# Will this change to a Trainium2 kernel pass its check?

The kernel runs 3 model parts in a row (pythia, phi, minicpm) on the 8 cores of one Trainium2 chip. It is written with Tile and Bass and kept as a source tree under src/, which a build step joins into one file. The check builds it, runs it in the instruction-level simulator with the race detector on, and compares the outputs with a reference. The source before the change passes.

## The change

~~~diff
--- a/src/minicpm/config.py
+++ b/src/minicpm/config.py
@@ -29,7 +29,7 @@
 ROW_END = ROW_SIN + 32
 WARM = dict(
     THIN2=(2, 1), THIN4=(4, 1), THIN6=(6, 1),
-    TAIL=(3, 1), BEFORE_FETCH=(5, 8), MIX=(2, 8), X2=(0, 24), ACTIVATION=(2, 4), SHARES=(0, 6),
+    TAIL=(3, 1), MIX=(2, 3), X2=(0, 24), ACTIVATION=(2, 4), SHARES=(0, 6),
 )
 def input_shard_spec():
     return {
--- a/src/minicpm/mix.py
+++ b/src/minicpm/mix.py
@@ -48,10 +48,10 @@
             env.mm(out[h][0 : cols.shape[1], n, :], cols, env.s4[:], start=n == 0)
     copy(env.dve, env.x2s[0:31, 0:10], out[0][0:31])
     copy(env.act, env.x2s[0:31, 10:20], out[1][0:31])
-def run(env, behind_mix):
+def run(env, sums, leave, behind_mix):
     apply_w_uv(env)
-    warm_bank(env, *WARM["BEFORE_FETCH"])
     behind_mix(send_mix(env))
+    sums([env.whole("sums_before", i)[:, 0:NL] for i in range(2)])
     clear_gate_slots(env)
     load_tables(env, "silu")
     warm_bank(env, *WARM["MIX"])
@@ -60,6 +60,7 @@
     apply_w_o(env)
     transpose_x2(env)
     send_x2(env)
+    leave()
     residual(env)
     warm_bank(env, *WARM["X2"])
 
--- a/src/minicpm/plan.py
+++ b/src/minicpm/plan.py
@@ -28,11 +28,9 @@
     hold(FRONT, SCORES, F32, mask=[B, CORES], cm=[B, KV], sm=[B, ROT], m7=[B, 2]),
     hold(FRONT, FFN, ones=[P, P], s4=[P, B]),
     hold(GIVEN, FFN, gmt=[P, KT_D]),
-    hold(CACHE, FFN, F32, mhalf=[P, BL]),
-    hold(CACHE, FRONT, sqjunk=[B, D], xt=[P, KT_D, B]),
-    hold(CACHE, FRONT, F32, ssum=[B, 1], ra=[B, 1], rab=[B, HQ]),
-    hold(FRONT, FRONT, wukt=[HE, HL, 2, P], qt=[HQ, HL * B]),
-    hold(FRONT, FRONT, F32, rat=[HQ, B]),
+    hold(FRONT, FFN, F32, mhalf=[P, BL]),
+    hold(FRONT, FRONT, xt=[P, KT_D, B], wukt=[HE, HL, 2, P], qt=[HQ, HL * B]),
+    hold(FRONT, FRONT, F32, ssum=[B, 1], ra=[B, 1], rab=[B, HQ], rat=[HQ, B]),
     hold(FRONT, SCORES, qsend=[B, HL * ROW], kvsend=[B, KV]),
     hold(FRONT, SCORES, qe=[P, 2, BL, 64], qr=[P, BL, 64]),
     hold(GIVEN, SCORES, qrecv=[B, HL * ROW], kvrecv=[B, KV]),
@@ -54,14 +52,13 @@
     hold(FFN, FFN, F32, gz=[P, 224], r2=[P, 1]),
     hold(FFN, FFN, h2t=[P, KT_D, B], sq2=[P, KT_D, B], sqs=[P, B], hid=[P, 224], hidt=[P, KT_F, B], hidr=[REM, B]),
     hold(FFN, FFN, psend=[P, CORES, NB], fin=[P, NB]),
-    banks(CACHE, CACHE, x_turned=(3, 4)),
-    banks(FRONT, FRONT, q=6, vectors=5, rms=7, latent=2, w_uk_turned=(3, 4)),
-    banks(FRONT, FRONT, absorbed=(0, 1), rotated=7, sums_before=(2, 1)),
+    banks(FRONT, FRONT, x_turned=(0, 1), q=6, vectors=5, rms=7, latent=2, w_uk_turned=(3, 4)),
+    banks(FRONT, FRONT, absorbed=(0, 1), rotated=7),
     banks(SCORES, SCORES, rope_turned=(0, 5), early_turned=(2, 3, 4, 5, 0, 1, 2, 3), lat_turned=(4, 5, 6, 7)),
     banks(SCORES, SCORES, newest=(6, 7), newest_turned=7, newest_scores=7, q_turned=(4, 0, 1)),
     banks(SCORES, CONTEXT, scores0=(0, 1, 2, 3), scores1=(4, 5, 6, 7)),
     banks(CONTEXT, CONTEXT, weights0=(0, 1, 2, 3), weights1=(1, 3, 4, 5, 1, 3), context=(0, 2), spread=(2, 6)),
-    banks(MIX, MIX, mixed=(0, 1, 2), mix_turned=(7, 0, 1, 3, 4), w_o=(2, 6), x2_turned=(3, 4)),
+    banks(MIX, MIX, mixed=(0, 1, 2), sums_before=(3, 4), mix_turned=(7, 0, 1, 3, 4), w_o=(2, 6), x2_turned=(3, 4)),
     banks(MIX, FFN, gate_up=5, out=6),
     banks(FFN, FFN, squares=7, hid_turned=(0, 1, 3, 4), shares=(2, 7, 0)),
 ]
--- a/src/minicpm/queries.py
+++ b/src/minicpm/queries.py
@@ -1,9 +1,9 @@
-from src.common.base import ACT, ALU, AX, BF16, F32, P
+from src.common.base import ACT, ALU, AX, F32, P
 from src.common.evacuate import copy
 from src.common.norm import inverse_root, row_squares
 from src.common.vectors import row_to_all_by_pe
 from src.minicpm.config import (
-    B, BL, C, CORES, D, EPS, H, HE, HL, HQ, KT_D, KV, NL, ROT, ROW, ROW_COS, ROW_END, ROW_GC, ROW_SIN, WQ_CHUNKS,
+    B, BL, C, CORES, D, EPS, H, HE, HL, HQ, KT_D, KV, ROT, ROW, ROW_COS, ROW_END, ROW_GC, ROW_SIN, WQ_CHUNKS,
 )
 from src.minicpm.exchanges import send_new_latent, send_queries
 def constants(env):
@@ -11,6 +11,7 @@
     env.pool.memset(env.qe[:], 0.0)
     env.pool.memset(env.cm[:], 1.0)
     env.dve.memset(env.ones[:], 1.0)
+    env.dve.memset(env.mhalf[:], -0.5)
 def query_padding(env):
     for tile, (a, b) in zip(env.wq, WQ_CHUNKS):
         env.pool.memset(tile[:, (b - a) * HL * HQ :], 0.0)
@@ -53,14 +54,14 @@
         env.dve.tensor_reduce(env.s4[:], env.ident[:].rearrange("p (g b) -> p b g", g=4), AX.X, ALU.add)
 def transpose_x(env):
     for half in range(2):
-        out, tiles = env.bank("x_turned", [P, 10, B], BF16), slice(10 * half, 10 * half + 10)
+        out = env.whole16("x_turned", half)[:, 0 : 10 * B].rearrange("p (t b) -> p t b", b=B)
+        tiles = slice(10 * half, 10 * half + 10)
         for t in range(10):
             env.tr(out[:, t, :], env.x[:, 10 * half + t :: KT_D], env.ident[0:B, 0:B])
         gain = env.gat[:, tiles].unsqueeze(2).to_broadcast([P, 10, B])
-        env.dve.tensor_tensor(env.xt[:, tiles, :], out[:], gain, ALU.mult)
-def rms_of_x(env):
-    env.dve.memset(env.mhalf[:], -0.5)
-    row_squares(env, env.ssum[:], env.x[:], env.sqjunk[:])
+        env.dve.tensor_tensor(env.xt[:, tiles, :], out, gain, ALU.mult)
+def rms_of_x(env, junk):
+    row_squares(env, env.ssum[:], env.x[:], junk)
     inverse_root(env, env.ra[:], env.ssum[:], D, EPS, env.mhalf)
     copy(env.dve, env.rab[:], env.ra[:].to_broadcast([B, HQ]))
 def rms_to_columns(env):
@@ -102,12 +103,11 @@
         src = env.whole("absorbed", bank)[32 * g : 32 * g + 32, 0:C]
         copy(env.dve if bank == 0 else env.act, dst[:, h, 0:C], src)
     copy(env.act, dst[:, :, C:ROW], env.whole("rotated")[0:B, 0 : HL * ROT].rearrange("b (h r) -> b h r", r=ROT))
-def ahead(env):
+def run(env, junk):
     transpose_x(env)
-    rms_of_x(env)
-def run(env, before):
+    transpose_w_uk(env)
+    rms_of_x(env, junk)
     project_queries(env, range(0, 10))
-    transpose_w_uk(env)
     rope_constants(env)
     rms_to_columns(env)
     project_new_latent(env)
@@ -117,7 +117,6 @@
     absorb_w_uk(env)
     new_latent_constants(env)
     arrived = send_queries(env)
-    before([env.whole("sums_before", i)[:, 0:NL] for i in range(2)])
     late_constants(env)
     return arrived
 
--- a/src/phi/down.py
+++ b/src/phi/down.py
@@ -81,16 +81,16 @@
 def finish(env, accs):
     for tt, acc in enumerate(accs):
         add_tile(env, tt, acc)
+def leave(env):
     for tt in range(TT):
         send_rows(env, tt)
-def run(env, hand_over, ahead):
+def run(env, hand_over):
     first_tile(env)
     partial = env.fresh("partial")
     second_tile(env, partial, *SHARED[0])
     sum_head(env)
     hand_over(env.head[:])
     second_tile(env, partial, *SHARED[1])
-    ahead()
     second_tile(env, partial, *SHARED[2])
     scatter_partial(env, "sum1", 1, partial)
 
--- a/src/phi/plan.py
+++ b/src/phi/plan.py
@@ -7,7 +7,7 @@
 FIRST, EARLY, LATE, UP, NORM, QK, V, DOWN = (
     "pythia.up", "pythia.down", "pythia.late", "phi.up", "phi.norm", "phi.qk", "phi.v", "phi.down",
 )
-TAIL, STORED = "minicpm.queries", "minicpm.context"
+FRONT, TAIL, STORED = "minicpm.queries", "minicpm.mix", "minicpm.ffn"
 def w_up(n0, n1):
     return dict(list(by_cut("wup", UP_CUTS, lambda n: [P, n, FL]).items())[n0:n1])
 PLAN = [
@@ -41,7 +41,7 @@
     hold(QK, V, F32, neg=[P, TT, HL], up_bias=[P, JT]),
     hold(QK, DOWN, F32, sums=[P, TT, HL]),
     hold(QK, DOWN, p0=[P, HL, P], p1=[P, HL, T], v=[P, TT, NL]),
-    hold(QK, DOWN, hid=[P, JT, T]),
+    hold(QK, FRONT, hid=[P, JT, T]),
     hold(QK, TAIL, **each("recv", [[P, N_CORES, CHUNKS, CW]] * TT)),
     hold(DOWN, DOWN, pT=[P, HL, 3 * P], mix=[P, TT, 3 * P], mixT0=[P, 3, P], mixT1=[P, 3, P]),
     hold(DOWN, DOWN, partial=[P, N_CORES, CHUNKS, CW]),
--- a/src/schedule.py
+++ b/src/schedule.py
@@ -11,6 +11,7 @@
 from src.minicpm import mix as minicpm_mix
 from src.minicpm import plan as minicpm_plan
 from src.minicpm import queries as minicpm_queries
+from src.minicpm.config import B
 from src.phi import down as phi_down
 from src.phi import exchanges as phi_exchanges
 from src.phi import loads as phi_loads
@@ -79,7 +80,7 @@
     phi_qkv.run_v(two)
     enter("phi.down")
     stream.run("minicpm_cache_loads", minicpm_loads.cache_loads(three))
-    phi_down.run(two, lambda rows: hand_to_minicpm(two, three, rows), lambda: minicpm_queries.ahead(three))
+    phi_down.run(two, lambda rows: hand_to_minicpm(two, three, rows))
     for rows in one.rows.values():
         rows.store(one)
 def hand_to_minicpm(two, three, rows):
@@ -90,7 +91,7 @@
     enter("minicpm.queries")
     three.by_hand()
     minicpm_queries.constants(three)
-    arrived = minicpm_queries.run(three, lambda accs: phi_down.finish(two, accs))
+    arrived = minicpm_queries.run(three, two.hid[0:B].rearrange("b j t -> b (j t)"))
     gate_up = minicpm_loads.gate_up(three)
     stream.run("minicpm_main_loads", minicpm_loads.w_o(three) + gate_up[:-1], arrived)
     enter("minicpm.scores")
@@ -99,7 +100,8 @@
     minicpm_attention.run_context(three)
     enter("minicpm.mix")
     last = gate_up[-1:] + minicpm_loads.down_loads(three)
-    minicpm_mix.run(three, lambda arrived: stream.run("minicpm_down_loads", last, arrived))
+    last_loads = lambda arrived: stream.run("minicpm_down_loads", last, arrived)
+    minicpm_mix.run(three, lambda accs: phi_down.finish(two, accs), lambda: phi_down.leave(two), last_loads)
     for rows in two.rows:
         rows.store(two)
     enter("minicpm.ffn")
~~~

## Review

The change moves phi's finish, which sums what arrived, from minicpm.queries to minicpm.mix and extends the lifetime of several tiles. In src/phi/down.py, what do first_tile, second_tile and add_tile read and write, and which tiles of phi must live until the moved calls?

~~~text
$ cat -n src/phi/down.py | sed -n '1,80p'
1	from src.common.evacuate import add, copy
2	from src.common.partials import EVERY, HALVES, add_up, chunk_of, sum_cores
3	from src.common.pipeline import copied
4	from src.common.vectors import add_to_residual
5	from src.common.weave import Woven
6	from src.phi.attention import mix_values, transpose_p, turn_mix
7	from src.phi.config import CHUNKS, CW, HEAD, JT, N_CORES, P, REST, SHARED, TT
8	from src.phi.exchanges import scatter_partial, send_rows
9	def hidden_products(env, acc, tt, c, j0, j1, slots=EVERY, **ends):
10	    tokens = slice(tt * P, (tt + 1) * P)
11	    for j in range(j0, j1):
12	        start, stop = ends.get("first") == j, ends.get("last") == j
13	        w = chunk_of(env.wdown[j][:], c, CHUNKS, slots)
14	        last = env.pe.matmul(acc, env.hid[:, j, tokens], w, start=start, stop=stop)
15	    return last
16	def mix_products(env, acc, tt, c, slots=EVERY, stop=False):
17	    for j in range(2):
18	        w = chunk_of(env.wo[j][:], c, CHUNKS, slots)
19	        last = env.pe.matmul(acc, env.mixT[tt][:, j, :], w, start=False, stop=stop and j == 1)
20	    return last
21	def rest_products(env, tt, accs, start):
22	    for n, (acc, c, slots) in enumerate(accs):
23	        rows = slice(n * REST, (n + 1) * REST)
24	        w = chunk_of(env.wo[2][rows, :], c, CHUNKS, slots)
25	        env.pe.matmul(acc, env.mixT[tt][rows, 2, :], w, start=start, stop=False)
26	def first_tile(env):
27	    acc = [env.bank("partial0", [P, N_CORES, CW]) for _ in range(CHUNKS)]
28	    steps = [(j, c) for j in range(JT) for c in range(CHUNKS)]
29	    mlp = Woven([lambda j=j, c=c: hidden_products(env, acc[c][:], 0, c, j, j + 1, first=0) for j, c in steps]).run
30	    mlp(8)
31	    transpose_p(env, 0)
32	    mlp(3)
33	    transpose_p(env, 1)
34	    mlp(4)
35	    mix_values(env, 0)
36	    mlp(2)
37	    mix_values(env, 1)
38	    prepare_residual(env)
39	    mlp(5)
40	    turn_mix(env, 0)
41	    mlp(4)
42	    turn_mix(env, 1)
43	    mlp()
44	    partial = env.fresh("partial")
45	    for c0, c1 in SHARED:
46	        rest_products(env, 0, [(acc[c][:], c, EVERY) for c in range(c0, c1)], start=False)
47	        for c in range(c0, c1):
48	            mix_products(env, acc[c][:], 0, c, stop=True)
49	            copy(env.act if c % 2 else env.dve, partial[:, :, c, :], acc[c][:])
50	    scatter_partial(env, "head", 0, partial, slice(0, HEAD))
51	    scatter_partial(env, "sum0", 0, partial, slice(HEAD, P))
52	def second_tile(env, partial, c0, c1):
53	    tt, halves = 1, c1 == CHUNKS
54	    pieces = [(c, slots) for c in range(c0, c1) for slots in (HALVES if halves else (EVERY,))]
55	    cores = lambda slots: slots.stop - slots.start
56	    banks = [env.bank("partial1", [P, cores(slots), CW]) for _, slots in pieces]
57	    def step(n):
58	        (c, slots), acc = pieces[n], banks[n][:]
59	        def fill():
60	            if n == 0:
61	                rest_products(env, tt, [(bank[:], *piece) for bank, piece in zip(banks, pieces)], start=True)
62	            mix_products(env, acc, tt, c, slots)
63	            return hidden_products(env, acc, tt, c, 0, JT, slots, last=JT - 1)
64	        return copied(env, fill, acc, partial[:, slots, c, :], [banks[n]])
65	    steps = [step(n) for n in range(len(pieces))]
66	    finished = [env.hid, env.mixT[tt], partial, *env.wdown, *env.wo]
67	    env.pipeline.run(steps, len(steps), [env.act], finished, name=f"phi_down_{c0}")
68	def prepare_residual(env):
69	    for tt in range(TT):
70	        add_to_residual(env, env.total[tt][:], env.xres[:, tt, :], env.bsum[:])
71	def sum_head(env):
72	    recv, total = (env.numbered(name, 0)[0:HEAD] for name in ("recv", "total"))
73	    recv, reader = recv.rearrange("p r c n -> p r (c n)"), env.exchange.arrivals_only
74	    sum_cores(env.dve, env.head[:], recv, total, env.two[:], reader)
75	def add_tile(env, tt, acc):
76	    recv, mine = env.numbered("recv", tt)[:].rearrange("p r c n -> p r (c n)"), env.numbered("mine", tt)
77	    add_up(env, acc, [recv[:, r, :] for r in range(N_CORES)], env.exchange.arrivals_only, start=True)
78	    add(env.dve, mine[:], acc, env.numbered("total", tt)[:])
79	    if tt == 0:
80	        copy(env.pool, mine[0:HEAD], env.head[:])
~~~

src/phi/down.py shows env.hid in the finished list at line 66 and, at lines 75 to 80, recv, total and head read and mine written. Which phases does src/phi/plan.py give these tiles, and which tiles use TAIL and STORED?

~~~text
$ cat -n src/phi/plan.py | sed -n '1,80p'
1	from src.common.arena import banks, by_cut, each, hold
2	from src.common.base import F32, N_CORES, P
3	from src.phi.config import (
4	    CHUNKS, CW, D, DC, E, FIRST_CUTS, FL, HEAD, HL, JT, KC, KD, KS, LATE_QKS, NL, NORM_CUT, ROT, ROWS, T, TT, UP_CUTS,
5	    UP_DOWNS,
6	)
7	FIRST, EARLY, LATE, UP, NORM, QK, V, DOWN = (
8	    "pythia.up", "pythia.down", "pythia.late", "phi.up", "phi.norm", "phi.qk", "phi.v", "phi.down",
9	)
10	TAIL, STORED = "minicpm.queries", "minicpm.context"
11	def w_up(n0, n1):
12	    return dict(list(by_cut("wup", UP_CUTS, lambda n: [P, n, FL]).items())[n0:n1])
13	PLAN = [
14	    hold(FIRST, UP, **w_up(0, FIRST_CUTS)),
15	    hold(EARLY, LATE, gain_bias=[2 * KS, DC]),
16	    hold(EARLY, UP, x=[P, TT, D], **w_up(FIRST_CUTS, NORM_CUT)),
17	    hold(EARLY, NORM, **w_up(NORM_CUT, len(UP_CUTS))),
18	    hold(LATE, QK, **each("wqk", [[P, 2, KC, NL]] * LATE_QKS)),
19	    hold(EARLY, UP, cos=[P, TT, ROT], sin=[P, TT, ROT], bup=[P, JT]),
20	    hold(EARLY, UP, F32, stats=[P, TT, KS * 6], eps=[P, 1]),
21	    hold(LATE, NORM, xg0=[P, KC, TT, P + 2]),
22	    hold(LATE, NORM, F32, gbf=[P, KD, 2]),
23	    hold(EARLY, V, F32, mask=[P, P]),
24	    hold(LATE, UP, F32, mv=[P, TT, 2], s32=[P, 2, TT]),
25	    hold(LATE, UP, parts0=[P, 2, TT], parts1=[P, 2, TT]),
26	    hold(UP, UP, biases=[1, len(ROWS), NL], bout=[P, 2, NL]),
27	    hold(UP, NORM, xg1=[P, KD - KC, TT, P + 2]),
28	    hold(UP, NORM, F32, scaled=[P, KC, T]),
29	    hold(UP, NORM, F32, 2, shifts=[P, KC, T]),
30	    hold(UP, V, F32, cos2=[P, TT, 2, ROT], sin2=[P, TT, 2, ROT], spread=[P, 2, T], bupf=[P, JT]),
31	    hold(UP, V, bqkv=[P, 3, NL]),
32	    hold(UP, DOWN, xres=[P, TT, NL]),
33	    hold(UP, DOWN, F32, bsum=[P, NL]),
34	    hold(UP, V, **each("wv", [[P, KC, NL]] * KS)),
35	    hold(NORM, V, F32, saved=[P, JT, TT, P + 2]),
36	    hold(UP, V, hT=[P, KD, T]),
37	    hold(UP, DOWN, **each("wdown", [[P, D]] * UP_DOWNS)),
38	    hold(NORM, DOWN, **{f"wdown{j}": [P, D] for j in range(UP_DOWNS, JT)}, **each("wo", [[P, D]] * 3)),
39	    hold(QK, V, qk=[P, TT, 2 * HL, E], qkT=[E, 2 * HL, T]),
40	    hold(QK, V, F32, qk_full=[P, 2, NL], rot_a=[P, 2 * HL, 2 * ROT], rot_b=[P, 2 * HL, 2 * ROT]),
41	    hold(QK, V, F32, neg=[P, TT, HL], up_bias=[P, JT]),
42	    hold(QK, DOWN, F32, sums=[P, TT, HL]),
43	    hold(QK, DOWN, p0=[P, HL, P], p1=[P, HL, T], v=[P, TT, NL]),
44	    hold(QK, DOWN, hid=[P, JT, T]),
45	    hold(QK, TAIL, **each("recv", [[P, N_CORES, CHUNKS, CW]] * TT)),
46	    hold(DOWN, DOWN, pT=[P, HL, 3 * P], mix=[P, TT, 3 * P], mixT0=[P, 3, P], mixT1=[P, 3, P]),
47	    hold(DOWN, DOWN, partial=[P, N_CORES, CHUNKS, CW]),
48	    hold(DOWN, TAIL, head=[HEAD, NL]),
49	    hold(DOWN, DOWN, F32, two=[HEAD, 2, NL], inverse=[P, TT, HL]),
50	    hold(DOWN, STORED, mine0=[P, NL], mine1=[P, NL]),
51	    hold(DOWN, TAIL, F32, **each("total", [[P, NL]] * TT)),
52	    banks(LATE, LATE, gains=5),
53	    banks(LATE, UP, turned=(6, 7)),
54	    banks(UP, UP, up=(0, 1, 2, 3, 4, 5), spread=7),
55	    banks(QK, QK, qk=(6, 0)),
56	    banks(QK, V, qk_turned=(2, 7), scores=(6, 5, 0, 1)),
57	    banks(V, V, v=(3, 4)),
58	    banks(DOWN, DOWN, p_turned=(6, 0), mix=(1, 6), mix_turned=(0, 1)),
59	    banks(DOWN, DOWN, partial0=(7, 2, 5, 3, 4), partial1=(0, 6, 1, 7, 2, 5)),
60	]
~~~

In src/minicpm/plan.py, which tiles carry the phases CACHE, FRONT and MIX?

~~~text
$ cat -n src/minicpm/plan.py | sed -n '1,72p'
1	from src.common.arena import banks, by_cut, each, hold
2	from src.common.base import F32, P
3	from src.minicpm.config import (
4	    B, BL, C, CORES, D, FL, H, HE, HL, HQ, KT_D, KT_F, KV, NB, NL, REM, ROT, ROW, ROW_END, ST, WD_CHUNKS, WG_CHUNKS, WQ_CHUNKS,
5	)
6	GIVEN, EARLY, CACHE, FRONT, SCORES, CONTEXT, MIX, FFN = (
7	    "phi.qk", "phi.v", "phi.down", "minicpm.queries", "minicpm.scores", "minicpm.context", "minicpm.mix", "minicpm.ffn",
8	)
9	def pairs(**shapes):
10	    return {k: v for name, shape in shapes.items() for k, v in each(name, [shape] * 2).items()}
11	PLAN = [
12	    hold(GIVEN, FFN, x=[B, D]),
13	    hold(EARLY, MIX, xs=[B, NL]),
14	    hold(GIVEN, FRONT, gat=[P, KT_D], rows=[1, ROW_END]),
15	    hold(EARLY, FRONT, wkv=[P, KT_D, KV], wuk=[P, 2, HL * HE]),
16	    hold(EARLY, FRONT, **by_cut("wq", WQ_CHUNKS, lambda n: [P, n * HL * HQ + 32])),
17	    hold(EARLY, SCORES, rot0=[P, 32, ROT]),
18	    hold(CACHE, SCORES, rot1=[P, 32, ROT]),
19	    hold(EARLY, CONTEXT, lat0=[P, ST, C]),
20	    hold(CACHE, CONTEXT, **{f"lat{i}": [P, ST, C] for i in range(1, BL)}),
21	    hold(CACHE, MIX, wuv=[P, 2, H, HE]),
22	    hold(FRONT, MIX, wo=[P, 4, 5, NL]),
23	    hold(FRONT, FFN, **by_cut("wg", WG_CHUNKS, lambda n: [P, 2, n, FL])),
24	    hold(FRONT, FRONT, rope=[P, ROT]),
25	    hold(FRONT, FRONT, F32, cs=[P, 2], nsin=[P, 1]),
26	    hold(FRONT, SCORES, sel4=[B, BL], sel=[B, BL, 64], gcb=[P, C]),
27	    hold(FRONT, CONTEXT, idp=[P, 2, H]),
28	    hold(FRONT, SCORES, F32, mask=[B, CORES], cm=[B, KV], sm=[B, ROT], m7=[B, 2]),
29	    hold(FRONT, FFN, ones=[P, P], s4=[P, B]),
30	    hold(GIVEN, FFN, gmt=[P, KT_D]),
31	    hold(CACHE, FFN, F32, mhalf=[P, BL]),
32	    hold(CACHE, FRONT, sqjunk=[B, D], xt=[P, KT_D, B]),
33	    hold(CACHE, FRONT, F32, ssum=[B, 1], ra=[B, 1], rab=[B, HQ]),
34	    hold(FRONT, FRONT, wukt=[HE, HL, 2, P], qt=[HQ, HL * B]),
35	    hold(FRONT, FRONT, F32, rat=[HQ, B]),
36	    hold(FRONT, SCORES, qsend=[B, HL * ROW], kvsend=[B, KV]),
37	    hold(FRONT, SCORES, qe=[P, 2, BL, 64], qr=[P, BL, 64]),
38	    hold(GIVEN, SCORES, qrecv=[B, HL * ROW], kvrecv=[B, KV]),
39	    hold(GIVEN, MIX, mrecv=[P, 640]),
40	    hold(GIVEN, FFN, x2t=[P, KT_D, B], precv=[P, CORES, NB]),
41	    hold(SCORES, SCORES, rott=[P, BL * 4, P], **each("kt", [[P, ST, P, 2]] * BL)),
42	    hold(SCORES, SCORES, dexp=[B, CORES, KV], junk=[P, C], ncol=[P, 2, 6]),
43	    hold(SCORES, SCORES, F32, nrow=[B, KV], nturn=[B, ROT], ssq=[P, 2], rst=[P, 2]),
44	    hold(SCORES, CONTEXT, nlat=[P, 2, C + ROT]),
45	    hold(SCORES, CONTEXT, F32, snew=[P, 2]),
46	    hold(SCORES, CONTEXT, pm=[P, 8, P, 2]),
47	    hold(CONTEXT, CONTEXT, **pairs(ptw=[P, 2, 8, H, 2], dg=[P, 2, H])),
48	    hold(SCORES, CONTEXT, F32, **pairs(mx=[P, 4], m4=[P, 1], nb=[P, 1], sums=[P, 5])),
49	    hold(CONTEXT, CONTEXT, F32, **pairs(total=[P, 1], rs=[P, 1], rsb=[P, 2, H])),
50	    hold(CONTEXT, MIX, ctxt=[P, 2, BL, H]),
51	    hold(MIX, MIX, mixrow=[P, 640], mixt=[P, 5, 4, B]),
52	    hold(MIX, FFN, part=[P, NL], x2s=[B, KT_D, B]),
53	    hold(CONTEXT, FFN, wdr=[REM, D], **by_cut("wd", WD_CHUNKS, lambda n: [P, n, D]), wdl0=[P, D // 2], wdl1=[P, D // 2]),
54	    hold(FFN, FFN, F32, gz=[P, 224], r2=[P, 1]),
55	    hold(FFN, FFN, h2t=[P, KT_D, B], sq2=[P, KT_D, B], sqs=[P, B], hid=[P, 224], hidt=[P, KT_F, B], hidr=[REM, B]),
56	    hold(FFN, FFN, psend=[P, CORES, NB], fin=[P, NB]),
57	    banks(CACHE, CACHE, x_turned=(3, 4)),
58	    banks(FRONT, FRONT, q=6, vectors=5, rms=7, latent=2, w_uk_turned=(3, 4)),
59	    banks(FRONT, FRONT, absorbed=(0, 1), rotated=7, sums_before=(2, 1)),
60	    banks(SCORES, SCORES, rope_turned=(0, 5), early_turned=(2, 3, 4, 5, 0, 1, 2, 3), lat_turned=(4, 5, 6, 7)),
61	    banks(SCORES, SCORES, newest=(6, 7), newest_turned=7, newest_scores=7, q_turned=(4, 0, 1)),
62	    banks(SCORES, CONTEXT, scores0=(0, 1, 2, 3), scores1=(4, 5, 6, 7)),
63	    banks(CONTEXT, CONTEXT, weights0=(0, 1, 2, 3), weights1=(1, 3, 4, 5, 1, 3), context=(0, 2), spread=(2, 6)),
64	    banks(MIX, MIX, mixed=(0, 1, 2), mix_turned=(7, 0, 1, 3, 4), w_o=(2, 6), x2_turned=(3, 4)),
65	    banks(MIX, FFN, gate_up=5, out=6),
66	    banks(FFN, FFN, squares=7, hid_turned=(0, 1, 3, 4), shares=(2, 7, 0)),
67	]
~~~

The printed lines show that hid, recv, head, total and mine get longer lives. The hazards are SBUF room, reuse of hid by row_squares without wait, arrival waits and release of recv. Which lines in src/ name by_hand, arrivals_only, settle, fresh or finished?

~~~text
$ grep -rnE 'by_hand|arrivals_only|settle|finished|def whole|def store|def fresh|def send_rows|def wait' src
src/pythia/sums.py:56:    sum_cores(env.dve, mine, g.recv[:], start, env.two, env.exchange.arrivals_only)
src/pythia/sums.py:59:def settle(env):
src/pythia/sums.py:60:    env.exchange.settle()
src/pythia/sums.py:65:def store_handed_on(env, x):
src/pythia/sums.py:71:    fold_rows(env, ps[:], g.recv[:], select, env.xlast[:], env.spread[:], env.exchange.arrivals_only)
src/pythia/down.py:30:        finished = [env.parts[n]] * complete + [bank] * (k >= end - 4)
src/pythia/down.py:31:        return copied(env, lambda: down_matmuls(env, acc, i, c, slots), acc, out[:, :, c - c0, :], finished)
src/pythia/down.py:62:            sums.settle(env)
src/schedule.py:72:    exchange.settle_last()
src/schedule.py:91:    three.by_hand()
src/common/handover.py:23:    def store(self, env):
src/common/stream.py:36:    def wait(self, after):
src/common/order.py:2:def wait_for(tc, inst, after, reason):
src/common/exchange.py:34:    def settle(self, seat=None, blocking=False):
src/common/exchange.py:57:    def settle_last(self):
src/common/exchange.py:59:            self.settle(seat, blocking=True)
src/common/exchange.py:93:    def arrivals_only(self, reader):
src/common/exchange.py:95:    def store(self, queue, rank, out, src, row=None):
src/common/program.py:32:    def fresh(self, name):
src/common/program.py:41:    def by_hand(self):
src/common/program.py:43:    def whole(self, name, i=0):
src/common/program.py:45:    def whole16(self, name, i=0):
src/common/pipeline.py:8:    def run(self, steps, banks, engines, finished, name):
src/common/pipeline.py:23:            done[(self.free, counts[-1])] += finished
src/phi/down.py:66:    finished = [env.hid, env.mixT[tt], partial, *env.wdown, *env.wo]
src/phi/down.py:67:    env.pipeline.run(steps, len(steps), [env.act], finished, name=f"phi_down_{c0}")
src/phi/down.py:73:    recv, reader = recv.rearrange("p r c n -> p r (c n)"), env.exchange.arrivals_only
src/phi/down.py:77:    add_up(env, acc, [recv[:, r, :] for r in range(N_CORES)], env.exchange.arrivals_only, start=True)
src/phi/exchanges.py:11:def send_rows(env, tt):
src/minicpm/exchanges.py:23:def store(env):
src/minicpm/keys.py:39:    finished = [env.kt[i], env.numbered("lat", i), env.identf, *banks[0], *banks[1]]
src/minicpm/keys.py:40:    env.pipeline.run([step(0), step(1)], 2, [env.dve, env.act], finished, name=f"early_latents{i}")
~~~

In src/common/arena.py, how are the phases turned into places in SBUF?

~~~text
$ cat -n src/common/arena.py | sed -n '1,80p'
1	from math import prod
2	from src.common.base import BF16, F32, P, STAGES
3	SBUF_BYTES = 212832
4	ALIGN = 32
5	N_BANKS = 8
6	BANK = 2048
7	SIZE = {BF16: 2}
8	class Stay:
9	    def __init__(self, name, first, last):
10	        self.name, self.first, self.last = name, STAGES.index(first), STAGES.index(last)
11	    def meets(self, other):
12	        return self.first <= other.last and other.first <= self.last
13	    def check(self, name, stage):
14	        assert self.first <= stage <= self.last, f"{name} has no place in {STAGES[stage]}"
15	class Slot(Stay):
16	    def __init__(self, name, shape, dtype, first, last, bufs):
17	        super().__init__(name, first, last)
18	        self.shape, self.dtype, self.bufs = shape, dtype, bufs
19	        self.offset, self.made, self.tile = 0, 0, None
20	    @property
21	    def step(self):
22	        return -(-prod(self.shape[1:]) * SIZE.get(self.dtype, 4) // ALIGN) * ALIGN
23	    @property
24	    def size(self):
25	        return self.step * self.bufs
26	    @property
27	    def end(self):
28	        return self.offset + self.size
29	class Banks(Stay):
30	    def __init__(self, name, first, last, numbers):
31	        super().__init__(name, first, last)
32	        self.numbers, self.taken = numbers if isinstance(numbers, tuple) else (numbers,), 0
33	        assert all(0 <= n < N_BANKS for n in self.numbers), name
34	    def next(self):
35	        self.taken += 1
36	        return self.numbers[(self.taken - 1) % len(self.numbers)]
37	    def of(self, i):
38	        self.taken += 1
39	        return self.numbers[i]
40	def hold(first, last, /, dtype=BF16, bufs=1, **shapes):
41	    return [Slot(name, shape, dtype, first, last, bufs) for name, shape in shapes.items()]
42	def banks(first, last, /, **numbers):
43	    return [Banks(name, first, last, n) for name, n in numbers.items()]
44	def each(name, shapes):
45	    return {f"{name}{i}": shape for i, shape in enumerate(shapes)}
46	def by_cut(name, cuts, shape):
47	    return each(name, (shape(k1 - k0) for k0, k1 in cuts))
48	def find_cut(cuts, k):
49	    return next((i, k - k0) for i, (k0, k1) in enumerate(cuts) if k0 <= k < k1)
50	def pack_in_order(slots, meeting, near, careful):
51	    placed = set()
52	    for slot in slots:
53	        free, at, size = [], 0, slot.size
54	        for start, end in sorted((o.offset, o.end) for o in meeting[slot] if o in placed):
55	            if at + size <= start:
56	                free += [at, start - size]
57	            at = max(at, end)
58	        if at + size <= SBUF_BYTES or not free:
59	            free.append(at)
60	        taken = [(o.offset, o.end) for o in near[slot] if o in placed] if slot.first >= careful else ()
61	        slot.offset = min(free, key=lambda x: (sum(a < x + size and x < b for a, b in taken), x))
62	        placed.add(slot)
63	    return max(s.end for s in placed)
64	def pack(slots):
65	    slots = list(slots)
66	    meeting = {s: [o for o in slots if o is not s and o.meets(s)] for s in slots}
67	    near = {s: [o for o in slots if o.last + 1 == s.first or s.last + 1 == o.first] for s in slots}
68	    for careful, tries in (*((STAGES.index(s), 80) for s in ("phi.up", "phi.norm", "phi.qk")), (len(STAGES), 300)):
69	        order = sorted(slots, key=lambda s: (s.first, -s.last, -s.size, s.name))
70	        for _ in range(tries):
71	            size = pack_in_order(order, meeting, near, careful)
72	            if size <= SBUF_BYTES:
73	                return size
74	            order.sort(key=lambda s: s.end <= SBUF_BYTES)
75	    return size
76	class Arena:
77	    def __init__(self, stack, tc, plans):
78	        stays = [(f"{layer}.{s.name}", s) for layer, plan in plans.items() for part in plan for s in part]
79	        self.slots = {name: s for name, s in stays if isinstance(s, Slot)}
80	        self.banks = {name: s for name, s in stays if isinstance(s, Banks)}
~~~

In src/common/exchange.py, what do the lines from 81 on do on the reading of arrivals?

~~~text
$ cat -n src/common/exchange.py | sed -n '81,160p'
81	            ])
82	            if seat.rank == 0:
83	                self.cc.wait_inc(self.slots[name], inc, acquire=[buffer])
84	    def swap(self, name, pieces, buffer):
85	        self.waiting.remove(name)
86	        for seat in seats(self.tc, ENG.Pool):
87	            mate = seat.rank ^ 1
88	            self.send(name, seat, mate, pieces(seat.rank))
89	            self.cc.wait_inc(self.slots[name], seat.engines(mate, seat.rank), acquire=[buffer])
90	    def arrive(self, name, *buffers):
91	        self.waiting.remove(name)
92	        return self.cc.wait_inc(self.slots[name], self.coming.pop(name), acquire=list(buffers))
93	    def arrivals_only(self, reader):
94	        return no_wait(self.tc, reader, self.triggers, "the arrivals cover the data")
95	    def store(self, queue, rank, out, src, row=None):
96	        queue.dma_start(out=out, in_=src, cond=rank == 0, max_dma_last_dim=row)
97	def scatter_columns(exchange, name, recv, mine, arrive=True):
98	    exchange.broadcast(name, [(recv, mine)], rearrange="R p S n -> S p R n")
99	    return exchange.arrive(name, recv) if arrive else None
100	def scatter_rows(exchange, name, recv, mine, each):
101	    exchange.broadcast(name, [(recv, mine)], rearrange="R (S i) f -> S (R i) f", sizes={"i": each})
102	    return exchange.arrive(name, recv)
103	def gather_rows(exchange, name, recv, mine):
104	    exchange.broadcast(name, [(recv, mine)], repeat="R p f -> S (R p) f")
105	    return exchange.arrive(name, recv)
106	def gather_columns(exchange, name, recv, mine, runs):
107	    by_core = recv.rearrange("p (c r f) -> p c r f", c=runs, r=N_CORES)
108	    exchange.broadcast(name, [(by_core, mine)], repeat="R p c f -> S p c R f")
109	    return exchange.arrive(name, recv)
~~~

src/common/arena.py lines 10 to 12 and 50 to 75 keep slots whose stages meet from overlapping and look for a packing within 212832 bytes; src/common/exchange.py lines 90 to 94 name the buffers in the acquire of wait_inc in arrive, and hand the reader and the triggers to no_wait in arrivals_only. The room and the packing remain open. Which sizes does src/minicpm/config.py give?

~~~text
$ cat -n src/minicpm/config.py | sed -n '1,60p'
1	from src.common.base import ALL_CORES, N_CORES
2	CORES = N_CORES
3	B = 32
4	BL = 4
5	D = 2560
6	KT_D = 20
7	HL = 5
8	H = 40
9	HQ = 96
10	HE = 64
11	ROT = 32
12	C = 256
13	ROW = C + ROT
14	KV = 36
15	ST = 16
16	NL = 320
17	FL = 800
18	KT_F = 6
19	REM = 32
20	NB = 80
21	EPS = 1e-6
22	SCALE = 0.102062073
23	WQ_CHUNKS = ((0, 14), (14, 20))
24	WG_CHUNKS = ((0, 5), (5, 10), (10, 15), (15, 20))
25	WD_CHUNKS = ((0, 2), (2, 4), (4, 5))
26	ROW_GC = 0
27	ROW_COS = ROW_GC + C
28	ROW_SIN = ROW_COS + 32
29	ROW_END = ROW_SIN + 32
30	WARM = dict(
31	    THIN2=(2, 1), THIN4=(4, 1), THIN6=(6, 1),
32	    TAIL=(3, 1), BEFORE_FETCH=(5, 8), MIX=(2, 8), X2=(0, 24), ACTIVATION=(2, 4), SHARES=(0, 6),
33	)
34	def input_shard_spec():
35	    return {
36	        "w_q": (None, ALL_CORES),
37	        "w_kv": (None, ALL_CORES),
38	        "lat_past": (ALL_CORES, None, None),
39	        "rot_past": (ALL_CORES, None, None),
40	        "w_uk": (None, ALL_CORES, None),
41	        "w_o": (None, ALL_CORES),
42	        "w_gate": (None, ALL_CORES),
43	        "w_up": (None, ALL_CORES),
44	        "w_down": (ALL_CORES, None),
45	    }
~~~

Which sizes does src/phi/config.py give for JT, T, NL, CHUNKS, CW and HEAD?

~~~text
$ cat -n src/phi/config.py | sed -n '1,50p'
1	from src.common.base import ALL_CORES, N_CORES, P
2	T = 256
3	TT = T // P
4	D = 2560
5	KC = 4
6	KD = D // P
7	KS = KD // KC
8	DC = P * KC
9	LATE_QKS = 5
10	UP_DOWNS = 4
11	UP_CUTS = (*((k, k + 1) for k in range(4)), *((k, k + 2) for k in range(4, KD, 2)))
12	FIRST_CUTS = 6
13	NORM_CUT = 9
14	HEADS = 32
15	HL = HEADS // N_CORES
16	E = 80
17	ROT = 16
18	NL = HL * E
19	FL = 10240 // N_CORES
20	JT = FL // P
21	CHUNKS = 5
22	CW = NL // CHUNKS
23	REST = NL - 2 * P
24	ROWS = ("b_q", "b_k", "b_v", "b_o", "b_down")
25	SCALE = 0.111803399
26	EPS = 1e-5
27	MASKED = -1e30
28	SHARED = ((0, 2), (2, 4), (4, 5))
29	HEAD = 32
30	def input_shard_spec():
31	    by_column, by_entry = (None, ALL_CORES), (ALL_CORES,)
32	    return {
33	        "w_q": by_column, "b_q": by_entry,
34	        "w_k": by_column, "b_k": by_entry,
35	        "w_v": by_column, "b_v": by_entry,
36	        "w_o": (ALL_CORES, None), "b_o": by_entry,
37	        "w_up": by_column, "b_up": by_entry,
38	        "w_down": (ALL_CORES, None), "b_down": by_entry,
39	    }
~~~

In src/phi/exchanges.py, where does scatter_partial wait for its arrival, and what does send_rows send?

~~~text
$ cat -n src/phi/exchanges.py | sed -n '1,40p'
1	from src.common.exchange import scatter_columns
2	from src.common.handover import Rows
3	from src.phi.config import NL, P, TT
4	NAMES = ("head", *(f"{what}{tt}" for what in ("sum", "out") for tt in range(TT)), "next")
5	def buffers(env):
6	    env.rows = [Rows(env, f"rows{tt}", tt * P, P) for tt in range(TT)]
7	    return [*(env.numbered("recv", tt)[:] for tt in range(TT)), *(rows.dram[:, :] for rows in env.rows)]
8	def scatter_partial(env, name, tt, partial, rows=slice(0, P)):
9	    recv, mine = (tile[rows].rearrange("p r c n -> p r (c n)") for tile in (env.numbered("recv", tt), partial))
10	    scatter_columns(env.exchange, name, recv, mine)
11	def send_rows(env, tt):
12	    rows = env.rows[tt]
13	    env.exchange.to_root([rows.route(env, f"out{tt}", env.numbered("mine", tt)[:], rows.by_column(0, NL))])
~~~

JT 10 times T 256 gives 2560 entries, equal to D, so the junk view of hid fits x. Line 10 of src/phi/exchanges.py passes recv to scatter_columns, which calls arrive with it right after the broadcast. In src/common/pipeline.py, what does the finished list do to hid, which row_squares is now to write?

~~~text
$ cat -n src/common/pipeline.py | sed -n '1,60p'
1	from src.common.evacuate import copy
2	def copied(env, fill, acc, out, tiles):
3	    return fill, lambda: [copy(env.act, out, acc)], tiles
4	class Pipeline:
5	    def __init__(self, tc):
6	        self.tc = tc
7	        self.full, self.free = tc.alloc_semaphore("pipeline_full"), tc.alloc_semaphore("pipeline_free")
8	    def run(self, steps, banks, engines, finished, name):
9	        pe, counts, done = self.tc.nc.tensor, [], {}
10	        assert len(engines) == 1 or banks >= len(steps) and not any(tiles for _, _, tiles in steps), name
11	        with self.tc.tile_critical(name=name, done=done):
12	            for n, (fill, drain, tiles) in enumerate(steps):
13	                if n >= banks:
14	                    pe.wait_ge(self.free, counts[n - banks])
15	                fill().then_inc(self.full, 1)
16	                for engine in engines:
17	                    engine.wait_ge(self.full, n + 1)
18	                drained = drain()
19	                for inst in drained:
20	                    inst.then_inc(self.free, 1)
21	                counts.append((counts[-1] if counts else 0) + len(drained))
22	                done[(self.free, counts[-1])] = list(tiles)
23	            done[(self.free, counts[-1])] += finished
24	            done[(self.full, len(steps))] = []
~~~

src/common/pipeline.py line 23 ties hid to the last count of pipeline_free. What do the pages of docs/ say on tile_critical, on done counts and on semaphores that are used again in a following critical section?

~~~text
$ grep -rnE 'critical|zero region|2 ?KB region|pending group' docs
(library or docs, not printed)
~~~

The grep pointed to docs/trainium-docs/programming-models/02-tile.md lines 118 to 155 for sections with done. Two phi_down sections now follow each other, with hid written by row_squares afterwards. How do sections with done treat a later access to a listed tile and the counts of a semaphore used again?

~~~text
$ cat -n docs/trainium-docs/programming-models/02-tile.md | sed -n '134,180p'
(library or docs, not printed)
~~~

Lines 147 to 157 of the Tile page answer that, with done=, the values are counted from where each section begins, and that code after the section which depends on what its body does with a tile in the list is held until that tile's value is reached, so the write to hid is ordered. The packed offsets and the reuse of partial's bytes stay open and are weighed as unlikely to fail. Does the changed kernel pass the check?

## Verdict

1. The change moves the phi sums behind send_mix, send_rows behind send_x2, and the x transposes and rms into minicpm.queries, with hid as junk.
2. Arrival waits: src/phi/exchanges.py line 10 and exchange.py lines 90 to 92 name recv in the acquire of wait_inc at the scatter, before both places of the sums; arrivals_only drops dependencies on triggers, not this wait.
3. hid: 10 times 256 gives 2560 entries, equal to D. The pipeline lists hid under its last count (pipeline.py line 23), and the Tile page says that later code which depends on what the section does with hid is held until that count, and that values are counted from where each section begins.
4. Lifetimes: recv, head and total reach minicpm.mix, mine reaches minicpm.ffn, hid reaches minicpm.queries; each covers its moved use, mine also its late send.
5. Weightiest risk: room. recv 10240, head 640 and total 2560 bytes stay longer; the minicpm.scores sum likely stays below 212832, but the packed offsets were not worked out. Whether new tiles reuse the bytes of partial during its send also stays open. Both are weighed as unlikely to fail.

Forecast: passes.

## The check

~~~text
tile_stack_pythia_phi_minicpm.py: 49 modules, 2689 lines
Relative error of output 0 in the simulator: 4.090e-03
Relative error of output 1 in the simulator: 5.884e-03
Relative error of output 2 in the simulator: 7.574e-03
1 passed
~~~

## What the pass rests on

The check passed, so no hazard fired; it did not show why. The sums in minicpm.mix read recv with the dependencies on triggers dropped by arrivals_only, so the acquire list of the arrivals may carry the order. What does wait_inc in lib/concourse/tile.py do with acquire, and is an empty list accepted?

~~~text
$ cat -n lib/concourse/tile.py | sed -n '729,808p'
(library or docs, not printed)
~~~

Which lines of src/ use scatter_columns, arrive and scatter_partial, so that a patch can take the acquired buffer from the two sums without touching another exchange?

~~~text
$ grep -rnE 'scatter_columns|\.arrive\(|scatter_partial|def first_tile|wait_inc' src
src/pythia/sums.py:3:from src.common.exchange import Block, scatter_columns, scatter_rows
src/pythia/sums.py:51:        scatter_columns(env.exchange, f"sum{g.m}", here, part(env, n).rearrange("p s c n -> p s (c n)"), arrive=False)
src/pythia/sums.py:53:            env.exchange.arrive(f"sum{g.m}", g.recv[:])
src/common/exchange.py:38:        self.cc.wait_inc(self.sent, count, acquire_for_writing=self.sources, block_collective=blocking)
src/common/exchange.py:72:                    self.cc.wait_inc(self.slots[name], self.rooted[name] * engines, acquire=[buffer])
src/common/exchange.py:83:                self.cc.wait_inc(self.slots[name], inc, acquire=[buffer])
src/common/exchange.py:89:            self.cc.wait_inc(self.slots[name], seat.engines(mate, seat.rank), acquire=[buffer])
src/common/exchange.py:92:        return self.cc.wait_inc(self.slots[name], self.coming.pop(name), acquire=list(buffers))
src/common/exchange.py:97:def scatter_columns(exchange, name, recv, mine, arrive=True):
src/common/exchange.py:99:    return exchange.arrive(name, recv) if arrive else None
src/common/exchange.py:102:    return exchange.arrive(name, recv)
src/common/exchange.py:105:    return exchange.arrive(name, recv)
src/common/exchange.py:109:    return exchange.arrive(name, recv)
src/phi/down.py:8:from src.phi.exchanges import scatter_partial, send_rows
src/phi/down.py:26:def first_tile(env):
src/phi/down.py:50:    scatter_partial(env, "head", 0, partial, slice(0, HEAD))
src/phi/down.py:51:    scatter_partial(env, "sum0", 0, partial, slice(HEAD, P))
src/phi/down.py:95:    scatter_partial(env, "sum1", 1, partial)
src/phi/exchanges.py:1:from src.common.exchange import scatter_columns
src/phi/exchanges.py:8:def scatter_partial(env, name, tt, partial, rows=slice(0, P)):
src/phi/exchanges.py:10:    scatter_columns(env.exchange, name, recv, mine)
src/minicpm/exchanges.py:2:from src.common.exchange import gather_rows, scatter_columns, scatter_rows
src/minicpm/exchanges.py:17:    scatter_columns(env.exchange, "shares", env.precv[:], env.psend[:])
~~~

The wait_inc docstring answers that, where acquire names buffers that the peers wrote, each subsequent access to them on this core, be it a read or a write, is held until the arrivals are in; held too are this core's writes to an SBUF write block shared by those buffers, and a crossbar transpose that is scheduled behind the marker; whether an empty list is accepted was not shown, so the patch names another shared buffer instead. Only scatter_partial carries the three phi scatters. Which lines of src/ use a DMA transpose, which could give the sums the same order by another way?

~~~text
$ grep -rnE 'dma_start_transpose|dma_transpose|transpose=|DmaTranspose|xbar' src
(nothing)
~~~

The grep over src/ for five spellings of a DMA transpose showed no line, so no such line was found that would order the sums. The wait for sum1 is tied to recv by line 10 of src/phi/exchanges.py: scatter_columns passes recv to arrive, which names it in acquire at line 92 of src/common/exchange.py. Does the check fail when the arrival of sum1 names another shared buffer?

The acquire of recv1 by the arrival of sum1 makes the add_up matmuls of the second tile, now in minicpm.mix, wait for the partial sums of the other cores. arrivals_only removes the dependencies of these matmuls on the triggers, so the position behind send_mix alone gives them no declared wait. If the arrival names the DRAM rows of tile 1 instead, which leave uses later, the matmuls can read recv1 without an order to the remote writes. The race detector should then likely report a data race between a remote write of recv1 and the read by PE.

~~~diff
--- a/src/phi/exchanges.py
+++ b/src/phi/exchanges.py
@@ -7,7 +7,8 @@
     return [*(env.numbered("recv", tt)[:] for tt in range(TT)), *(rows.dram[:, :] for rows in env.rows)]
 def scatter_partial(env, name, tt, partial, rows=slice(0, P)):
     recv, mine = (tile[rows].rearrange("p r c n -> p r (c n)") for tile in (env.numbered("recv", tt), partial))
-    scatter_columns(env.exchange, name, recv, mine)
+    scatter_columns(env.exchange, name, recv, mine, arrive=False)
+    env.exchange.arrive(name, env.rows[1].dram[:, :] if name == "sum1" else recv)
 def send_rows(env, tt):
     rows = env.rows[tt]
     env.exchange.to_root([rows.route(env, f"out{tt}", env.numbered("mine", tt)[:], rows.by_column(0, NL))])
~~~

The build likely succeeds, and the race detector should report a RaceCondition on recv1 between a remote write of the sum1 scatter and the add_up matmul on PE that reads it in minicpm.mix.

~~~text
tile_stack_pythia_phi_minicpm.py: 49 modules, 2690 lines
E   concourse.bass_interp.WorkerRaceCondition: Worker process crashed during simulation: 1 (exit code 1), 2 (exit code 1), 3 (exit code 1), 4 (exit code 1), 5 (exit code 1), 6 (exit code 1), 7 (exit code 1), 8 (exit code 1)
E   Worker 1 raised bass_rust.RaceCondition: Multi-core race on phi_recv1_7474: prior op issued by core 0, current op issued by core 0 (detected on core 0)
E   READ(phi_recv1_7474) without proper synchronization with prior op WRITE(phi_recv1_7474) that updates collective_3_88 to 34, but this READ only waited on collective_3_88 >= 32.
E   Prior Instruction I-8020 :  PL RemoteDMABroadcastHostgenTriggerAnt wait:S[pipeline_free]>=34 out=[dt.bfloat16@phi_recv1_7474_set:[[2560, 128], [1, 2560]]] in=[dt.bfloat16@phi_partial_7895_set:[[2560, 128], [1, 2560]]] contiguous_bytes=640 remote_sem=116 remote_sem_name=collective_3_88 local_sem_update=SyncUpdate(sync_type='semaphore', id=151, ant_name='DMAHOSTGEN3_88', update_mode='sem-add-imm', update_value=16, update_reg=None) src_stride_d=640 src_stride_i=262144 src_stride_j=0 dst_stride_s=640 dst_stride_i=262144 dst_stride_j=0 dim_i=128 dim_j=1 dst_shared=False cce=0 cce_dtype=0 replica_group_size=8 port_peer_only=False  layer=timed_kernel
E   Current Instruction I-8952 :  PE Matmult out=[dt.float32@minicpm_bank4_8028_set:[[512, 128], [1, 320]]] in=[dt.bfloat16@phi_recv1_7474_set:[[2560, 128], [1, 320]], dt.bfloat16@common_ident_100_set:[[128, 128], [1, 128]]] start_tensor_calc=True stop_tensor_calc=True tile_size=(128, 128) tile_position=(0, 0) ldweights=False  layer=timed_kernel
E   Prior WRITE AP: PhysicalAccessPattern(ap=[[2560, 128], [1, 320]], offset=0, dtype=dt.bfloat16, dynamic_ap_info=None, memref='phi_recv1_7474', memsetref='phi_recv1_7474_set', shape_register=None, bass_ap=None)
E   Current READ AP: PhysicalAccessPattern(ap=[[2560, 128], [1, 320]], offset=0, dtype=dt.bfloat16, dynamic_ap_info=None, memref='phi_recv1_7474', memsetref='phi_recv1_7474_set', shape_register=None, bass_ap=None)
E   Shadow view of prior WRITE:2504
E   Shadow view of current READ:2504
E   Prior Instruction Traceback:
E     File "test_sim_stack_pythia_phi_minicpm.py", line 1161, in test_tile_stack_pythia_phi_minicpm
E       _rtest()
E     File "test_sim_stack_pythia_phi_minicpm.py", line 867, in test_tile_stack_pythia_phi_minicpm
E       _ret = tile_stack_pythia_phi_minicpm_kernel(tc, ins, outs)
E     File "src/main.py:9, in tile_stack_pythia_phi_minicpm_kernel
E       schedule__run(tc, ins, outs)
E     File "src/schedule.py:36, in schedule__run
E       schedule__run_phi(program, one, two, three)
E     File "src/schedule.py:83, in schedule__run_phi
E       phi_down__run(two, lambda rows: schedule__hand_to_minicpm(two, three, rows))
E     File "src/phi/down.py:95, in phi_down__run
E       phi_exchanges__scatter_partial(env, "sum1", 1, partial)
E     File "src/phi/exchanges.py:10, in phi_exchanges__scatter_partial
E       common_exchange__scatter_columns(env.exchange, name, recv, mine, arrive=False)
E     File "src/common/exchange.py:98, in common_exchange__scatter_columns
E       exchange.broadcast(name, [(recv, mine)], rearrange="R p S n -> S p R n")
E     File "src/common/exchange.py:44, in broadcast
E       self.coming[name] += self.cc.remote_dma_broadcast_einops(
E     File "concourse/tile.py", line 989, in remote_dma_broadcast_einops
E     File "concourse/bass.py", line 830, in remote_dma_broadcast_einops
E   Current Instruction Traceback:
E     File "test_sim_stack_pythia_phi_minicpm.py", line 1161, in test_tile_stack_pythia_phi_minicpm
E       _rtest()
E     File "test_sim_stack_pythia_phi_minicpm.py", line 867, in test_tile_stack_pythia_phi_minicpm
E       _ret = tile_stack_pythia_phi_minicpm_kernel(tc, ins, outs)
E     File "src/main.py:9, in tile_stack_pythia_phi_minicpm_kernel
E       schedule__run(tc, ins, outs)
E     File "src/schedule.py:37, in schedule__run
...
E     File "src/common/partials.py:15, in common_partials__add_up
E       reader(env.pe.matmul(acc, env.ident[:], part, start=start and i == 0, stop=True, skip_group_check=True))
E   caused by RuntimeError: in instruction I-8952: OpDebugInfo(OpDebugInfoData { op_name: None, tensorizer_id: None, filename: Some("tile_stack_pythia_phi_minicpm.py"), lineno: Some(1049), bass_funcname: Some("common_partials__add_up"), kernel_name: Some("test_tile_stack_pythia_phi_minicpm:timed_kernel"), 
E   (The other workers' errors are in this exception's `raised`, and on stderr.)
1 failed
~~~

## Why

The change moves phi's sums from minicpm.queries to minicpm.mix; the scatter of sum1 stays in phi.down. The add_up matmuls read recv1 without dependencies on the triggers (arrivals_only), but the wait_inc in arrive (src/common/exchange.py, line 92) names recv1 in acquire. By the wait_inc docstring in lib/concourse/tile.py, this core's subsequent accesses to such a buffer, written by peers, await the arrivals. With the DRAM rows of tile 1 named instead, a RaceCondition came: a PE matmul of add_up read phi_recv1 after waiting for collective_3_88 >= 32, while the sum1 write updates it to 34. The runs do not isolate the longer tile lives, hid as junk or the new banks.

With recv1 named, the sums passed in minicpm.queries before the change and in minicpm.mix after it; with those rows named, the read in minicpm.mix raced.

Read before the verdict: src/phi/down.py:1-80, src/phi/plan.py:1-80, src/minicpm/plan.py:1-72, src/common/arena.py:1-80, src/common/exchange.py:81-160, src/minicpm/config.py:1-60, src/phi/config.py:1-50, src/phi/exchanges.py:1-40, src/common/pipeline.py:1-60, docs/trainium-docs/programming-models/02-tile.md:134-180.
